# Will this change to a Trainium2 kernel pass its check?

The kernel runs 3 model parts in a row (pe, gru, lumina) on the 8 cores of one Trainium2 chip. It is written with Tile and Bass and kept as a source tree under src/, which a build step joins into one file. The check builds it, runs it in the instruction-level simulator with the race detector on, and compares the outputs with a reference. The source before the change passes.

## The change

~~~diff
--- a/src/gru/layer.py
+++ b/src/gru/layer.py
@@ -27,5 +27,5 @@
     steps.run(k, g, entry.spread, entry.last, between)
     tables.use(k, tables.ATTENTION)
     late = output.rows(k, g, 4, 2, 0, [(k.dve, g.mul_n[5])], sb.g_y1[:, 1])
-    return g, late, lambda: output.rows(k, g, 0, 4, 2, [(k.act, g.sig_z[5])], sb.g_y1[:, 0])
+    return g, late, lambda: output.rows(k, g, 0, 4, 3, [], sb.g_y1[:, 0])
 
--- a/src/gru/plan.py
+++ b/src/gru/plan.py
@@ -5,20 +5,20 @@
 ROWS = (
     ("g_w_in", W0, (P, 6, 2304), BF, "down", "gru"),
     ("g_w_back", W0 + 27648, (P, 6, 2304), BF, "down", "gru"),
-    ("g_w_o", W0 + 55296, (P, 6, 768), BF, "down", "gru_out"),
+    ("g_w_o", W0 + 55296, (P, 6, 768), BF, "down", "l_wo"),
     ("g_h", G0, (P, 2, 192), F32, "down", "gru"),
     ("g_hb", G0 + 1536, (P, 192), BF, "down", "gru"),
     ("g_hT", G0 + 1920, (P, 6, 7, 32), BF, "down", "gru_out"),
     ("g_xT", G0 + 4608, (P, 6, 6, 32), BF, "down", "gru_out"),
     ("g_b_in", G0 + 6912, (1, 2304), BF, "down", "gru"),
-    ("g_b_o", G0 + 11520, (1, 768), BF, "down", "gru_out"),
+    ("g_b_o", G0 + 11520, (1, 768), BF, "down", "l_wo"),
     ("g_r", A0 + 25856, (P, 192), F32, "gru", "gru"),
     ("g_z", A0 + 26624, (P, 192), F32, "gru", "gru"),
     ("g_xn", A0 + 34688, (P, 2, 192), F32, "gru", "gru"),
     ("g_u", A0 + 28160, (P, 192), F32, "gru", "gru"),
     ("g_t", A0 + 28928, (P, 192), F32, "gru", "gru"),
     ("g_n", A0 + 29696, (P, 192), F32, "gru", "gru"),
-    ("g_hC", A0 + 33536, (P, 6, 6, 16), BF, "gru", "gru_out"),
-    ("g_y1", A0 + 30464, (P, 2, 768), BF, "gru", "l_in"),
+    ("g_hC", A0 + 33536, (P, 6, 6, 16), BF, "gru", "l_wo"),
+    ("g_y1", A0 + 30464, (P, 2, 768), BF, "gru", "l_wo"),
 )
 
--- a/src/lumina/layer.py
+++ b/src/lumina/layer.py
@@ -1,7 +1,7 @@
 from src.common import tables
 from src.common.warm import warm
 from src.lumina import attention, enter, load, mlp, mod, output, project
-BANK_SPARE = 7
+BANK_SPARE = 2
 def prefetch_early(k):
     for key, out, in_ in load.projection_weights(k):
         k.stream.push(key, out, in_, [(k.pe, k.up_done[7])])
@@ -14,8 +14,7 @@
         self.batch, self.mark = enter.load_angles(k), None
     def make(self, k):
         self.mark = enter.tables(k, self.batch)
-def heads(k, angles):
-    ones = enter.blank(k)
+def heads(k, angles, ones):
     warm(k, BANK_SPARE, 8)
     h = enter.spread(k, mod.gains(k))
     turns, v = project.run(k, h, angles, ones)
--- a/src/lumina/mlp.py
+++ b/src/lumina/mlp.py
@@ -23,7 +23,7 @@
         k.dve.after(k.act, silu[j])
         hid[j] = k.dve.mark(nc.vector.tensor_mul(sb.l_hid[:, j], sb.l_sg[:, j % 2], up))
     return hid
-def run(k, x2_mark, sent):
+def run(k, x2_mark):
     nc, sb = k.nc, k.sb
     hid = hidden(k)
     k.stream.wait(k.pe, "l_down")
@@ -35,7 +35,7 @@
         for j in range(HC):
             k.pe.after(k.dve, hid[j])
             inst = nc.tensor.matmul(ps, lhsT=sb.l_w_down[:, j, m * P : (m + 1) * P], rhs=sb.l_hid[:, j], start=(j == 0), stop=(j == HC - 1))
-        spreads.append(reduce.spread(k, m, ps, k.pe.mark(inst), sent))
+        spreads.append(reduce.spread(k, m, ps, k.pe.mark(inst)))
     reduce.exchange(k, "ff", spreads, "h2")
     ff, mark = reduce.total(k, "ff", BANK_SUM, [])
     gate = mod.vector(k, GATE_M, 0, KC).unsqueeze(2).broadcast_to([P, KC, OWN])
--- a/src/lumina/output.py
+++ b/src/lumina/output.py
@@ -18,7 +18,7 @@
             k.pe.after(*spreads[m - 4])
         nc.tensor.matmul(ps, lhsT=sb.l_w_o[:, 0, cols], rhs=sb.l_mix[:, 0], start=True, stop=False)
         mark = k.pe.mark(nc.tensor.matmul(ps, lhsT=sb.l_w_o[0:64, 1, cols], rhs=sb.l_mix[0:64, 1], start=False, stop=True))
-        spreads.append(reduce.spread(k, m, ps, mark, 0))
+        spreads.append(reduce.spread(k, m, ps, mark))
     reduce.exchange(k, "att", spreads, "nall")
 def finish(k, x_mark):
     nc, sb = k.nc, k.sb
--- a/src/lumina/plan.py
+++ b/src/lumina/plan.py
@@ -58,12 +58,10 @@
     ("l_y", V0 + 29696, (P, 12, 32), BF, "l_down", "end"),
     ("l_yn", V0 + 30464, (32, 1536), BF, "l_down", "end"),
 )
-HEADS_USE = (
-    "k_mats", "k_eps", "k_minus", "v_cols", "l_mod", "l_g1", "l_g2", "l_nall", "l_hT", "l_cosT", "l_sinT",
-    "l_sq", "l_rs", "l_ln", "l_qg", "l_t1", "l_t2", "l_qa", "l_ka", "l_va", "l_PT", "l_lnr", "l_rl", "l_m2", "l_mix", "l_send", "l_recv", "l_w_qkv",
-    "l_w_o", "l_w_gate", "l_w_up", "l_w_down",
+MIDDLE_USE = (
+    "k_mats", "k_eps", "pe_y0", "g_w_o", "g_hC", "g_b_o", "g_y1", "l_mod", "l_g2", "l_recv", "l_x2", "l_xT", "l_x2b", "l_c", "l_sq2", "l_rstd",
+    "l_h2", "l_h2all",
 )
-MIDDLE_USE = ("k_mats", "k_eps", "l_mod", "l_g2", "l_recv", "l_x2", "l_xT", "l_x2b", "l_c", "l_sq2", "l_rstd", "l_h2", "l_h2all")
 TAIL_USE = (
     "k_mats", "l_mod", "l_recv", "l_x2", "l_h2all", "l_w_gate", "l_w_up", "l_w_down", "l_sg", "l_hid", "l_send", "l_c2", "l_y", "l_yn",
 )
--- a/src/lumina/reduce.py
+++ b/src/lumina/reduce.py
@@ -1,14 +1,14 @@
 from src.lumina.config import KC, OWN
-def spread(k, m, ps, mark, free):
+def spread(k, m, ps, mark):
     dst, src = k.sb.l_send[:, :, m], ps.rearrange("p (s t) -> p s t", t=OWN)
     line, copy = ((k.act, k.nc.scalar.copy), (k.dve, k.nc.vector.tensor_copy))[m % 2]
     line.after(k.pe, mark)
-    k.x.departed(line, free)
+    k.x.departed(line, k.send_free)
     return line, line.mark(copy(dst, src))
 def exchange(k, key, spreads, behind):
     for line, mark in spreads[-2:]:
         k.pool.after(line, mark)
-    k.x.scatter(key, k.sb.l_recv[:, :, :], k.sb.l_send[:, :, :, :].rearrange("p s m t -> p s (m t)"), (k.pool, behind))
+    k.send_free = k.x.scatter(key, k.sb.l_recv[:, :, :], k.sb.l_send[:, :, :, :].rearrange("p s m t -> p s (m t)"), (k.pool, behind))
 def total(k, key, bank, free):
     ps = k.sb.bank(bank)[:, 0 : KC * OWN]
     k.x.arrived(k.pe, key)
--- a/src/main.py
+++ b/src/main.py
@@ -16,7 +16,7 @@
         self.pe, self.act, self.dve = Line(tc, nc.tensor, "pe"), Line(tc, nc.scalar, "act"), Line(tc, nc.vector, "dve")
         self.pool, self.sp = Line(tc, nc.gpsimd, "pool"), Line(tc, nc.sync, "sp")
         self.stream, self.x = Stream(tc, self.sp), Exchange(tc, nc)
-        self.up_done = {}
+        self.up_done, self.send_free = {}, 0
         self.sb = Arena(tc.nc, [*consts.ROWS, *vectors.ROWS, *pe_plan.ROWS, *gru_plan.ROWS, *lumina_plan.ROWS])
         consts.name_matrices(self.sb)
 def input_shard_spec():
--- a/src/pe/plan.py
+++ b/src/pe/plan.py
@@ -40,7 +40,7 @@
     ("pe_h2", A0 + 15360, (P, 8, 160), BF, "wo", "up"),
     ("pe_rstd", A0 + 17920, (P, 2, 160), F32, "wo", "wo"),
     ("pe_hid", A0 + 29184, (P, 32, 160), BF, "up", "down"),
-    ("pe_y0", A0 + 19200, (P, 8, 160), BF, "down", "gru_out"),
+    ("pe_y0", A0 + 19200, (P, 8, 160), BF, "down", "l_wo"),
     ("pe_y0n", A0 + 21760, (P, 2, 1024), BF, "down", "gru_out"),
 )
 
--- a/src/schedule.py
+++ b/src/schedule.py
@@ -18,26 +18,28 @@
         angles = lumina.Angles(k)
         g, late, early = gru.run(k, entry)
         x = enter.norm_and_send(k, g, late)
+        ones = enter.blank(k)
         wide, narrow = mlp.rows(k, y)
+        k.pe.after(k.dve, narrow)
+        angles.make(k)
         k.x.arrived(k.pool, "nall")
         y0.send(k, 0, 128, sb.pe_y0n[:, 0], (k.act, wide))
         y0.send(k, 128, 32, sb.pe_y0n[0:32, 1], (k.dve, narrow))
+        lumina.prefetch_late(k)
+        lumina.heads(k, angles.mark, ones)
+        y0.arrived(k, k.sp)
+    with passage(k, "middle", plan.MIDDLE_USE, (y1,)):
         y1.send(k, 64, 32, sb.g_y1[0:32, 1], (k.act, late))
-        y1.send(k, 0, 64, sb.g_y1[0:64, 0], (k.act, early()))
-        angles.make(k)
-    with passage(k, "heads", plan.HEADS_USE, (y0, y1)):
-        lumina.prefetch_late(k)
-        lumina.heads(k, angles.mark)
+        first = early()
+        y1.send(k, 0, 64, sb.g_y1[0:64, 0], (k.act, first))
+        k.pe.after(k.act, first)
+        x2 = lumina.middle(k, x)
         y1.arrived(k, k.sp)
-        y0.arrived(k, k.sp)
-    y1.store(k, k.outs[1], 6, 0)
-    with passage(k, "middle", plan.MIDDLE_USE):
-        x2 = lumina.middle(k, x)
-        sent = k.x.sent
         k.x.arrived(k.sp, "h2")
     y0.store(k, k.outs[0], 10, 0)
+    y1.store(k, k.outs[1], 6, 0)
     with passage(k, "tail", plan.TAIL_USE, (y2,)):
-        rows = mlp_of_lumina.run(k, x2, sent)
+        rows = mlp_of_lumina.run(k, x2)
         y2.send(k, 0, 32, sb.l_yn[:, :], *rows)
         k.x.departed(k.pool, k.x.sent)
         y2.arrived(k, k.sp)
~~~

## Review

The change moves the early output rows of the GRU into a middle passage and drops the heads passage. What order of passages and sends does src/schedule.py hold before the change?

~~~text
$ cat -n src/schedule.py | sed -n '1,60p'
1	from concourse import mybir
2	from src.common.results import Rows
3	from src.common.sections import passage, trunk
4	from src.gru import layer as gru
5	from src.lumina import enter, plan
6	from src.lumina import layer as lumina
7	from src.lumina import mlp as mlp_of_lumina
8	from src.pe import layer as pe
9	from src.pe import mlp
10	def run(k):
11	    with k.tc.manual_schedule(engines={mybir.EngineType.SP}):
12	        stages(k)
13	def stages(k):
14	    sb = k.sb
15	    y0, y1, y2 = Rows(k, "y0", 160, 1024), Rows(k, "y1", 96, 768), Rows(k, "y2", 32, 1536)
16	    with trunk(k, "trunk"):
17	        y, entry = pe.run(k)
18	        angles = lumina.Angles(k)
19	        g, late, early = gru.run(k, entry)
20	        x = enter.norm_and_send(k, g, late)
21	        wide, narrow = mlp.rows(k, y)
22	        k.x.arrived(k.pool, "nall")
23	        y0.send(k, 0, 128, sb.pe_y0n[:, 0], (k.act, wide))
24	        y0.send(k, 128, 32, sb.pe_y0n[0:32, 1], (k.dve, narrow))
25	        y1.send(k, 64, 32, sb.g_y1[0:32, 1], (k.act, late))
26	        y1.send(k, 0, 64, sb.g_y1[0:64, 0], (k.act, early()))
27	        angles.make(k)
28	    with passage(k, "heads", plan.HEADS_USE, (y0, y1)):
29	        lumina.prefetch_late(k)
30	        lumina.heads(k, angles.mark)
31	        y1.arrived(k, k.sp)
32	        y0.arrived(k, k.sp)
33	    y1.store(k, k.outs[1], 6, 0)
34	    with passage(k, "middle", plan.MIDDLE_USE):
35	        x2 = lumina.middle(k, x)
36	        sent = k.x.sent
37	        k.x.arrived(k.sp, "h2")
38	    y0.store(k, k.outs[0], 10, 0)
39	    with passage(k, "tail", plan.TAIL_USE, (y2,)):
40	        rows = mlp_of_lumina.run(k, x2, sent)
41	        y2.send(k, 0, 32, sb.l_yn[:, :], *rows)
42	        k.x.departed(k.pool, k.x.sent)
43	        y2.arrived(k, k.sp)
44	    y2.store(k, k.outs[2], 2, 0)
~~~

The schedule showed a Rows object per result with send, arrived and store. What semaphores, queues and engine waits do Rows.send, Rows.arrived and Rows.store use in src/common/results.py?

~~~text
$ cat -n src/common/results.py | sed -n '1,70p'
1	from src.common.names import BF, CORES
2	RUN = 2048
3	class Rows:
4	    def __init__(self, k, name, rows, width):
5	        self.name, self.pieces = name, []
6	        self.buf = k.nc.dram_tensor(f"rows_{name}", [CORES, rows, width], BF)
7	        self.got = k.tc.alloc_semaphore(f"got_{name}")
8	    def send(self, k, at, n, src, *ready):
9	        key = f"{self.name}_{at}"
10	        for line, mark in ready:
11	            k.pool.after(line, mark)
12	        k.x.send(key, self.buf[:, at : at + n, :], src, repeat="R p f -> S R p f")
13	        self.pieces.append(key)
14	    def arrived(self, k, line):
15	        for key in self.pieces:
16	            k.x.arrived(line, key)
17	        line.e.clobber_nop([line.e.lower_ap(self.buf[:, :, :])])
18	        line.e.nop().then_inc(self.got, 1)
19	    def store(self, k, out, blocks, first):
20	        n = CORES * 16
21	        dst = out[first * n : (first + blocks) * n, :].rearrange("(i c b) d -> i c (b d)", c=CORES, b=16)
22	        src = self.buf[:, 16 * first : 16 * (first + blocks), :].rearrange("c (i b) d -> i c (b d)", b=16)
23	        for i in range(blocks):
24	            k.nc.sync.dma_start(out=dst[i], in_=src[i], cond=k.pid < 1, max_dma_last_dim=RUN)
~~~

The change moves the y0 and y1 sends behind other work and keeps a send count on k. Which files and lines of src/ name the exchange, its scatter, arrived and departed, and its counts?

~~~text
$ grep -rnE 'class |\.scatter\(|departed|\.sent\b|x\.arrived|send_free' src
src/main.py:11:class Kern:
src/pe/norm.py:5:class Norm:
src/pe/output.py:28:        k.x.arrived(k.pe, f"mix{j}")
src/pe/layer.py:10:class Loads:
src/pe/layer.py:44:    k.x.arrived(k.sp, "mix2")
src/pe/layer.py:62:        k.x.departed(line, k.x.sent)
src/pe/project.py:29:class Chunks:
src/pe/attention.py:9:class State:
src/pe/attention.py:60:        k.x.scatter(f"mix{j}", sb.pe_mixall[:, :, own : own + each], sb.pe_mix[:, :, own : own + each])
src/gru/layer.py:16:class Entry:
src/gru/steps.py:7:class Steps:
src/schedule.py:22:        k.x.arrived(k.pool, "nall")
src/schedule.py:36:        sent = k.x.sent
src/schedule.py:37:        k.x.arrived(k.sp, "h2")
src/schedule.py:42:        k.x.departed(k.pool, k.x.sent)
src/common/arena.py:16:class Arena:
src/common/lines.py:1:class Line:
src/common/lines.py:19:class Batch:
src/common/stream.py:2:class Stream:
src/common/results.py:3:class Rows:
src/common/results.py:16:            k.x.arrived(line, key)
src/common/rope.py:2:class Tables:
src/common/rope.py:25:class Turn:
src/common/exchange.py:1:class Exchange:
src/common/exchange.py:4:        self.left, self.sent = tc.alloc_semaphore("exchange_left"), 0
src/common/exchange.py:11:        self.sent += self.nc.gpsimd.remote_dma_broadcast_local_sem_inc
src/common/exchange.py:13:        return self.sent
src/common/exchange.py:23:    def departed(self, line, sent):
src/common/softmax.py:2:class Pass:
src/build.py:43:class Module:
src/build.py:112:            self.edit(n.lineno, line.index(n.name.encode(), line.index(b"class " if isinstance(n, ast.ClassDef) else b"def ", n.col_offset) + 4), n.name, self.prefix + n.name)
src/lumina/reduce.py:6:    k.x.departed(line, free)
src/lumina/reduce.py:11:    k.x.scatter(key, k.sb.l_recv[:, :, :], k.sb.l_send[:, :, :, :].rearrange("p s m t -> p s (m t)"), (k.pool, behind))
src/lumina/reduce.py:14:    k.x.arrived(k.pe, key)
src/lumina/layer.py:9:    k.x.arrived(k.sp, "nall")
src/lumina/layer.py:12:class Angles:
src/lumina/mlp.py:8:    k.x.arrived(k.pe, "h2")
src/lumina/mod.py:41:    k.x.arrived(k.dve, "mod")
src/lumina/enter.py:57:        k.x.arrived(line, "nall")
~~~

Results.py shows that send goes through k.x.send on the pool engine. Which semaphores and thresholds do send, scatter, arrived and departed use in src/common/exchange.py?

~~~text
$ cat -n src/common/exchange.py | sed -n '1,50p'
1	class Exchange:
2	    def __init__(self, tc, nc):
3	        self.tc, self.nc = tc, nc
4	        self.left, self.sent = tc.alloc_semaphore("exchange_left"), 0
5	        self.came = {}
6	    def send(self, key, dst, src, behind=None, **pattern):
7	        if behind:
8	            self.arrived(*behind)
9	        sem = self.tc.alloc_semaphore(f"came_{key}")
10	        self.nc.gpsimd.remote_dma_broadcast_einops(dst, src, sem, self.left, **pattern)
11	        self.sent += self.nc.gpsimd.remote_dma_broadcast_local_sem_inc
12	        self.came[key] = (sem, 16)
13	        return self.sent
14	    def gather(self, key, dst, src, behind=None):
15	        return self.send(key, dst, src, behind, repeat="R p f -> S p R f")
16	    def scatter(self, key, dst, src, behind=None):
17	        return self.send(key, dst, src, behind, rearrange="R p S f -> S p R f")
18	    def arrived(self, line, key):
19	        sem, value = self.came[key]
20	        if line.seen.get(key, 0) < value:
21	            line.e.wait_ge(sem, value)
22	            line.seen[key] = value
23	    def departed(self, line, sent):
24	        if line.seen.get("left", 0) < sent:
25	            line.e.wait_ge(self.left, sent)
26	            line.seen["left"] = sent
~~~

The diff changes BANK_SPARE and the heads function in src/lumina/layer.py. What is the complete order of the lumina stages and of their prefetches in that file?

~~~text
$ cat -n src/lumina/layer.py | sed -n '1,50p'
1	from src.common import tables
2	from src.common.warm import warm
3	from src.lumina import attention, enter, load, mlp, mod, output, project
4	BANK_SPARE = 7
5	def prefetch_early(k):
6	    for key, out, in_ in load.projection_weights(k):
7	        k.stream.push(key, out, in_, [(k.pe, k.up_done[7])])
8	def prefetch_late(k):
9	    k.x.arrived(k.sp, "nall")
10	    for key, out, in_ in load.mlp_weights(k):
11	        k.stream.push(key, out, in_, [(k.pe, k.down_done)])
12	class Angles:
13	    def __init__(self, k):
14	        self.batch, self.mark = enter.load_angles(k), None
15	    def make(self, k):
16	        self.mark = enter.tables(k, self.batch)
17	def heads(k, angles):
18	    ones = enter.blank(k)
19	    warm(k, BANK_SPARE, 8)
20	    h = enter.spread(k, mod.gains(k))
21	    turns, v = project.run(k, h, angles, ones)
22	    return output.partials(k, attention.run(k, turns, v))
23	def middle(k, x):
24	    x2 = output.finish(k, x)
25	    tables.use(k, tables.SILU)
26	    return x2
~~~

The plan rows of lumina share the arena with the GRU rows whose lifetimes the change stretches to l_wo. Which offsets and lifetimes do the rows of src/lumina/plan.py hold?

~~~text
$ cat -n src/lumina/plan.py | sed -n '1,75p'
1	from src.common.names import BF, F32, P
2	from src.pe.plan import A0
3	W0 = 68608
4	V0 = 4096
5	L0, L1 = A0, A0 + 29184 + 18048
6	ROWS = (
7	    ("l_w_qkv", W0, (P, 12, 576), BF, "down", "l_qkv"),
8	    ("l_w_o", W0 + 13824, (P, 2, 1536), BF, "down", "l_wo"),
9	    ("l_w_mod0", A0 + 29184, (P, 12, 640), BF, "wo", "wo"),
10	    ("l_w_mod3", A0 + 44544, (P, 12, 128), BF, "wo", "wo"),
11	    ("l_w_mod1", 4096, (P, 12, 256), BF, "att", "wo"),
12	    ("l_w_mod2", A0 + 20736, (P, 12, 128), BF, "wo", "wo"),
13	    ("l_w_gate", W0 + 47616, (P, 12, 512), BF, "gru", "l_ff"),
14	    ("l_w_up", W0 + 59904, (P, 12, 512), BF, "gru", "l_ff"),
15	    ("l_w_down", W0 + 72192, (P, 4, 1536), BF, "gru", "l_down"),
16	    ("l_silu", 3264, (P, 12), BF, "start", "wo"),
17	    ("l_modown", 3296, (P, 9), F32, "start", "gru"),
18	    ("l_mod", 3360, (P, 8, 9), F32, "start", "end"),
19	    ("l_g1", 3648, (P, 12), F32, "start", "end"),
20	    ("l_g2", 3712, (P, 12), F32, "start", "end"),
21	    ("l_th", 3776, (P, 12), F32, "start", "gru"),
22	    ("l_c0", 3872, (P, 12), F32, "start", "gru"),
23	    ("l_n", L0, (P, 768), BF, "l_in", "l_in"),
24	    ("l_nT", L0 + 1536, (P, 6, 32), BF, "l_in", "l_in"),
25	    ("l_nall", L0 + 7680, (P, 8, 6, 32), BF, "up", "l_in"),
26	    ("l_xT", L1, (P, 6, 32), BF, "l_in", "l_wo"),
27	    ("l_angx", W0 + 84480, (P, 8, 2, 32, 2), BF, "gru", "l_in"),
28	    ("l_angn", W0 + 86528, (P, 2, 2, 32), BF, "gru", "l_in"),
29	    ("l_cosT", W0 + 86784, (P, 256), BF, "gru", "l_qkv"),
30	    ("l_sinT", W0 + 87296, (P, 256), BF, "gru", "l_qkv"),
31	    ("l_recv", V0, (P, 8, 384), BF, "l_in", "l_down"),
32	    ("l_h2all", V0 + 6144, (P, 8, 12, 32), BF, "l_in", "l_ff"),
33	    ("l_hT", V0 + 12288, (P, 12, 256), BF, "l_in", "l_qkv"),
34	    ("l_sq", V0 + 18432, (P, 3, 256), BF, "l_qkv", "l_qkv"),
35	    ("l_rs", V0 + 19968, (P, 3, 256), F32, "l_qkv", "l_qkv"),
36	    ("l_ln", V0 + 23040, (P, 3, 256), F32, "l_qkv", "l_qkv"),
37	    ("l_qg", V0 + 26112, (P, 3, 256), BF, "l_qkv", "l_qkv"),
38	    ("l_t1", V0 + 27648, (P, 3, 256), BF, "l_qkv", "l_qkv"),
39	    ("l_t2", V0 + 29184, (P, 3, 256), BF, "l_qkv", "l_qkv"),
40	    ("l_qa", V0 + 30720, (P, 3, 256), BF, "l_in", "l_att"),
41	    ("l_ka", V0 + 32256, (P, 3, 256), BF, "l_in", "l_att"),
42	    ("l_va", V0 + 33792, (P, 2, 3, 128), BF, "l_in", "l_att"),
43	    ("l_PT", V0 + 35328, (P, 3, 2, 256), BF, "l_att", "l_att"),
44	    ("l_lnr", V0 + 38400, (P, 2, 256), F32, "l_att", "l_att"),
45	    ("l_rl", V0 + 40448, (P, 2, 256), F32, "l_att", "l_att"),
46	    ("l_m2", V0 + 42496, (P, 6), BF, "l_att", "l_att"),
47	    ("l_mix", V0 + 42528, (P, 2, 256), BF, "l_att", "l_wo"),
48	    ("l_send", V0 + 43552, (P, 8, 12, 32), BF, "l_wo", "l_down"),
49	    ("l_x2", V0 + 18432, (P, 12, 32), F32, "l_wo", "l_down"),
50	    ("l_x2b", V0 + 19968, (P, 12, 32), BF, "l_wo", "l_wo"),
51	    ("l_c", V0 + 20736, (P, 12, 32), F32, "l_wo", "l_wo"),
52	    ("l_sq2", V0 + 22272, (P, 12, 32), BF, "l_wo", "l_wo"),
53	    ("l_rstd", V0 + 23040, (P, 2, 32), F32, "l_wo", "l_wo"),
54	    ("l_h2", V0 + 23296, (P, 12, 32), BF, "l_wo", "l_wo"),
55	    ("l_hid", V0 + 24064, (P, 4, 256), BF, "l_ff", "l_down"),
56	    ("l_sg", V0 + 26112, (P, 2, 256), F32, "l_ff", "l_ff"),
57	    ("l_c2", V0 + 28160, (P, 12, 32), F32, "l_down", "l_down"),
58	    ("l_y", V0 + 29696, (P, 12, 32), BF, "l_down", "end"),
59	    ("l_yn", V0 + 30464, (32, 1536), BF, "l_down", "end"),
60	)
61	HEADS_USE = (
62	    "k_mats", "k_eps", "k_minus", "v_cols", "l_mod", "l_g1", "l_g2", "l_nall", "l_hT", "l_cosT", "l_sinT",
63	    "l_sq", "l_rs", "l_ln", "l_qg", "l_t1", "l_t2", "l_qa", "l_ka", "l_va", "l_PT", "l_lnr", "l_rl", "l_m2", "l_mix", "l_send", "l_recv", "l_w_qkv",
64	    "l_w_o", "l_w_gate", "l_w_up", "l_w_down",
65	)
66	MIDDLE_USE = ("k_mats", "k_eps", "l_mod", "l_g2", "l_recv", "l_x2", "l_xT", "l_x2b", "l_c", "l_sq2", "l_rstd", "l_h2", "l_h2all")
67	TAIL_USE = (
68	    "k_mats", "l_mod", "l_recv", "l_x2", "l_h2all", "l_w_gate", "l_w_up", "l_w_down", "l_sg", "l_hid", "l_send", "l_c2", "l_y", "l_yn",
69	)
~~~

The lumina plan uses W0 = 68608 and V0 = 4096, with A0 from src/pe/plan.py. With what W0 and G0 are the rows of src/gru/plan.py placed?

~~~text
$ cat -n src/gru/plan.py | sed -n '1,30p'
1	from src.common.names import BF, F32, P
2	from src.pe.plan import A0
3	W0 = 4096
4	G0 = A0 + 29184 + 10240
5	ROWS = (
6	    ("g_w_in", W0, (P, 6, 2304), BF, "down", "gru"),
7	    ("g_w_back", W0 + 27648, (P, 6, 2304), BF, "down", "gru"),
8	    ("g_w_o", W0 + 55296, (P, 6, 768), BF, "down", "gru_out"),
9	    ("g_h", G0, (P, 2, 192), F32, "down", "gru"),
10	    ("g_hb", G0 + 1536, (P, 192), BF, "down", "gru"),
11	    ("g_hT", G0 + 1920, (P, 6, 7, 32), BF, "down", "gru_out"),
12	    ("g_xT", G0 + 4608, (P, 6, 6, 32), BF, "down", "gru_out"),
13	    ("g_b_in", G0 + 6912, (1, 2304), BF, "down", "gru"),
14	    ("g_b_o", G0 + 11520, (1, 768), BF, "down", "gru_out"),
15	    ("g_r", A0 + 25856, (P, 192), F32, "gru", "gru"),
16	    ("g_z", A0 + 26624, (P, 192), F32, "gru", "gru"),
17	    ("g_xn", A0 + 34688, (P, 2, 192), F32, "gru", "gru"),
18	    ("g_u", A0 + 28160, (P, 192), F32, "gru", "gru"),
19	    ("g_t", A0 + 28928, (P, 192), F32, "gru", "gru"),
20	    ("g_n", A0 + 29696, (P, 192), F32, "gru", "gru"),
21	    ("g_hC", A0 + 33536, (P, 6, 6, 16), BF, "gru", "gru_out"),
22	    ("g_y1", A0 + 30464, (P, 2, 768), BF, "gru", "l_in"),
23	)
~~~

In gru/layer.py early now passes bank 3 and an empty wait list in place of bank 2 with sig_z[5]. Which banks, matmul operands and copies does src/gru/output.py use for the rows and what does it wait for?

~~~text
$ cat -n src/gru/output.py | sed -n '1,50p'
1	from src.common.names import P
2	from src.gru.config import FIRST_BLOCK, KC, SEQ, UNITS
3	def rows(k, g, first, steps, bank, free, out):
4	    nc, sb = k.nc, k.sb
5	    n, x0 = steps * SEQ, SEQ * (FIRST_BLOCK + first)
6	    ps = sb.bank(bank, 2)[0:n]
7	    for line, mark in free:
8	        k.pe.after(line, mark)
9	    k.pe.after(k.dve, g.compact[first + steps - 1])
10	    for i in range(8):
11	        k.stream.wait(k.pe, f"g_w_o{i}")
12	    for at, width in ((0, 512), (512, 256)):
13	        cols = slice(at, at + width)
14	        for c in range(KC):
15	            lhs = sb.g_hC[:, c, first : first + steps].rearrange("p s b -> p (s b)")
16	            nc.tensor.matmul(ps[:, cols], lhsT=lhs, rhs=sb.g_w_o[:, c, cols], start=(c == 0), stop=False)
17	        for c in range(at // P, (at + width) // P):
18	            nc.tensor.matmul(ps[:, c * P : (c + 1) * P], lhsT=sb.pe_y0[:, c, x0 : x0 + n], rhs=sb.k_ident[:, :], start=False, stop=False)
19	        inst = nc.tensor.matmul(ps[:, cols], lhsT=sb.k_ones[0:1, 0:n], rhs=sb.g_b_o[:, cols], start=False, stop=True)
20	    k.act.after(k.pe, k.pe.mark(inst))
21	    return k.act.mark(nc.scalar.copy(out[0:n], ps[:, 0:UNITS]))
~~~

Layer.py calls output.partials at the end of heads and output.finish at the start of middle. Which banks and waits do these functions hold in src/lumina/output.py, and on which engines?

~~~text
$ cat -n src/lumina/output.py | sed -n '1,70p'
1	from src.common import norm
2	from src.common.names import ALU, P
3	from src.common.warm import warm
4	from src.lumina import mod, reduce
5	from src.lumina.config import GATE_A, KC, OWN, SHIFT_M, TOKENS, WIDTH, XC
6	BANKS, BANK_SUM, BANKS_NORM, BANK_SPARE = (0, 1, 2, 6), 7, (3, 4), 5
7	def partials(k, mixed):
8	    nc, sb = k.nc, k.sb
9	    spreads = []
10	    for h in range(3):
11	        k.pe.after(k.dve, mixed[h])
12	    for i in range(2):
13	        k.stream.wait(k.pe, f"l_w_o{i}")
14	    for m in range(KC):
15	        ps = sb.bank(BANKS[m % 4])[:, 0:TOKENS]
16	        cols = slice(m * P, (m + 1) * P)
17	        if m >= 4:
18	            k.pe.after(*spreads[m - 4])
19	        nc.tensor.matmul(ps, lhsT=sb.l_w_o[:, 0, cols], rhs=sb.l_mix[:, 0], start=True, stop=False)
20	        mark = k.pe.mark(nc.tensor.matmul(ps, lhsT=sb.l_w_o[0:64, 1, cols], rhs=sb.l_mix[0:64, 1], start=False, stop=True))
21	        spreads.append(reduce.spread(k, m, ps, mark, 0))
22	    reduce.exchange(k, "att", spreads, "nall")
23	def finish(k, x_mark):
24	    nc, sb = k.nc, k.sb
25	    warm(k, BANK_SPARE, 20)
26	    att, mark = reduce.total(k, "att", BANK_SUM, [])
27	    gate = mod.vector(k, GATE_A, 0, KC).unsqueeze(2).broadcast_to([P, KC, OWN])
28	    k.dve.after(k.pe, mark)
29	    k.dve.chain(nc.vector.tensor_mul(sb.l_x2[:, :, :], att, gate))
30	    twice = sb.l_xT[:, :, :].rearrange("p c t -> p (c t)").unsqueeze(1).broadcast_to([P, 2, XC * OWN])
31	    x2 = sb.l_x2[:, :, :].rearrange("p (two c) t -> p two (c t)", two=2)
32	    k.dve.after(k.act, x_mark)
33	    k.dve.mark(nc.vector.tensor_tensor(out=sb.l_x2b[:, :, :].rearrange("p (two c) t -> p two (c t)", two=2), in0=x2, in1=twice, op=ALU.add))
34	    x2_mark = k.dve.mark(nc.vector.tensor_tensor(out=x2, in0=x2, in1=twice, op=ALU.add))
35	    h2 = norm.short_norm(
36	        k, x2_mark, sb.l_x2[:, :, :], sb.l_x2b[:, :, :], sb.l_c[:, :, :], sb.l_sq2[:, :, :], sb.l_rstd[:, 1], sb.l_rstd[:, 0], KC, OWN, WIDTH,
37	        sb.k_eps[:, 1:2], BANKS_NORM, sb.l_h2[:, :, :], sb.l_g2[:, :], mod.vector(k, SHIFT_M, 0, KC), lambda i: warm(k, BANK_SPARE, (3, 5)[i]),
38	    )
39	    k.pool.after(k.dve, h2)
40	    k.x.gather("h2", sb.l_h2all[:, :, :, :].rearrange("p r c t -> p r (c t)"), sb.l_h2[:, :, :].rearrange("p c t -> p (c t)"), (k.pool, "att"))
41	    warm(k, BANK_SPARE, 16)
42	    return x2_mark
~~~

Heads loses its call of enter.blank, and schedule.py adds a wait of the PE on narrow before angles.make. Which banks, tiles and engine waits do blank, tables, spread and norm_and_send use in src/lumina/enter.py?

~~~text
$ cat -n src/lumina/enter.py | sed -n '1,80p'
1	from src.common import consts, norm, rope
2	from src.common.lines import Batch
3	from src.common.names import ALU, P
4	from src.lumina import load, mod
5	from src.lumina.config import EPS, KC, SHIFT_A, XC
6	BANK_X, BANK_N, BANK_ANGLES = 5, 6, 7
7	def turn(k, rows, mark, bank, out, copier):
8	    ps = k.sb.bank_bf(bank)[:, 0 : XC * 32]
9	    k.pe.after(*mark)
10	    for c in range(XC):
11	        inst = k.nc.tensor.transpose(ps[:, c * 32 : (c + 1) * 32], rows[:, c * P : (c + 1) * P], k.sb.k_ident[0:32, 0:32])
12	    copier.after(k.pe, k.pe.mark(inst))
13	    copy = k.nc.scalar.copy if copier is k.act else k.nc.vector.tensor_copy
14	    return copier.mark(copy(out.rearrange("p c t -> p (c t)"), ps))
15	def norm_and_send(k, g, rows_mark):
16	    nc, sb = k.nc, k.sb
17	    y = sb.g_y1[0:32, 1]
18	    k.dve.after(k.act, rows_mark)
19	    for i in range(2):
20	        inst = nc.vector.bn_stats(sb.v_st[0:32, 0, i], y[:, 384 * i : 384 * i + 384])
21	    k.dve.chain(inst)
22	    stats = k.dve.mark(nc.vector.bn_aggr(sb.v_mv[0:32, 0], sb.v_st[0:32, 0].rearrange("p a b -> p (a b)")))
23	    rs = sb.v_rs[0:32, 0:1]
24	    k.pool.after(k.dve, stats)
25	    k.pool.chain(nc.gpsimd.tensor_scalar_add(rs, sb.v_mv[0:32, 0, 1:2], EPS))
26	    root = k.pool.mark(consts.inverse_root(k, rs, 1, 32))
27	    k.dve.after(k.pool, root)
28	    k.dve.after(k.dve, stats)
29	    n = k.dve.mark(nc.vector.tensor_scalar(out=sb.l_n[0:32, :], in0=y, scalar1=sb.v_mv[0:32, 0, 0:1], scalar2=rs, op0=ALU.subtract, op1=ALU.mult))
30	    k.pe.after(k.act, g.heads[6])
31	    k.pe.after(k.dve, g.tails[6])
32	    x = turn(k, y, (k.act, rows_mark), BANK_X, sb.l_xT[:, :, :], k.act)
33	    k.pool.after(k.dve, turn(k, sb.l_n[0:32, :], (k.dve, n), BANK_N, sb.l_nT[:, :, :], k.dve))
34	    k.x.gather("nall", sb.l_nall[:, :, :, :].rearrange("p r c t -> p r (c t)"), sb.l_nT[:, :, :].rearrange("p c t -> p (c t)"), (k.pool, "mod"))
35	    return x
36	def load_angles(k):
37	    batch = Batch(k.tc, "l_angles")
38	    k.pool.after(k.pe, k.down_done)
39	    load.angles(k, batch)
40	    return batch
41	def tables(k, batch):
42	    sb = k.sb
43	    batch.done(k.pool)
44	    angles = rope.Tables(sb.l_angx, BANK_ANGLES)
45	    angles.add(k, [(sb.l_angn[:, i], out[:, :].rearrange("p (c s b) -> p s c b", s=2, b=16)) for i, out in enumerate((sb.l_cosT, sb.l_sinT))])
46	    return angles.copied
47	def blank(k):
48	    nc, sb = k.nc, k.sb
49	    nc.vector.memset(sb.l_qa[64:128, :, :], 0.0)
50	    nc.vector.memset(sb.l_ka[64:128, :, :], 1.0)
51	    return k.dve.mark(nc.vector.memset(sb.l_va[:, :, :, :], 1.0))
52	def spread(k, gains):
53	    sb, marks = k.sb, []
54	    k.act.after(k.dve, gains)
55	    k.dve.after(k.dve, gains)
56	    for line in (k.dve, k.act):
57	        k.x.arrived(line, "nall")
58	    for c in range(KC):
59	        dst = sb.l_hT[:, c].rearrange("p (r t) -> p r t", t=32)
60	        line = (k.dve, k.act)[c % 2]
61	        marks.append((line, norm.affine(k, line, dst, sb.l_nall[:, :, c % XC], sb.l_g1[:, c : c + 1], mod.vector(k, SHIFT_A, c))))
62	    return marks
~~~

Still open are banks 3 and 4 in early and the exchange_left count with send_free below later sends. Which bank numbers do the lumina files use?

~~~text
$ grep -rnE 'BANK|bank\(|bank_bf\(|warm\(|Pass\(' src/lumina
src/lumina/reduce.py:13:    ps = k.sb.bank(bank)[:, 0 : KC * OWN]
src/lumina/output.py:6:BANKS, BANK_SUM, BANKS_NORM, BANK_SPARE = (0, 1, 2, 6), 7, (3, 4), 5
src/lumina/output.py:15:        ps = sb.bank(BANKS[m % 4])[:, 0:TOKENS]
src/lumina/output.py:25:    warm(k, BANK_SPARE, 20)
src/lumina/output.py:26:    att, mark = reduce.total(k, "att", BANK_SUM, [])
src/lumina/output.py:37:        sb.k_eps[:, 1:2], BANKS_NORM, sb.l_h2[:, :, :], sb.l_g2[:, :], mod.vector(k, SHIFT_M, 0, KC), lambda i: warm(k, BANK_SPARE, (3, 5)[i]),
src/lumina/output.py:41:    warm(k, BANK_SPARE, 16)
src/lumina/layer.py:4:BANK_SPARE = 7
src/lumina/layer.py:19:    warm(k, BANK_SPARE, 8)
src/lumina/mlp.py:4:BANKS_GATE, BANKS_UP, BANKS_DOWN, BANK_SUM, BANKS_ROWS = (0, 2), (1, 6), (3, 4, 5, 7), 0, (1, 2)
src/lumina/mlp.py:12:        gate, up = sb.bank(BANKS_GATE[j % 2])[:, 0:TOKENS], sb.bank(BANKS_UP[j % 2])[:, 0:TOKENS]
src/lumina/mlp.py:32:        ps = sb.bank(BANKS_DOWN[m % 4])[:, 0:TOKENS]
src/lumina/mlp.py:40:    ff, mark = reduce.total(k, "ff", BANK_SUM, [])
src/lumina/mlp.py:46:    low, high = (sb.bank_bf(b)[0:32] for b in BANKS_ROWS)
src/lumina/project.py:4:BANKS_MEAN, BANKS_V = (3, 4, 5), (6, 7)
src/lumina/project.py:15:    ps = sb.bank(i)[:, 0:TOKENS]
src/lumina/project.py:26:    ms = sb.bank(BANKS_MEAN[i])[:, 0:TOKENS]
src/lumina/project.py:29:    m = norm.root(k, BANKS_MEAN[i], TOKENS, mean, 1, sb.k_eps[:, 1:2], sb.l_ln[:, i], sb.l_rs[:, i])
src/lumina/project.py:32:    return k.dve.mark(nc.vector.scalar_tensor_tensor(out=sb.l_qg[:, i], in0=sb.bank(i)[:, 0:TOKENS], scalar=vectors.col(k, gain), in1=sb.l_rs[:, i], op0=ALU.mult, op1=ALU.mult))
src/lumina/project.py:35:    ps = sb.bank(BANKS_V[t])[:, 0:192]
src/lumina/mod.py:4:BANK = 7
src/lumina/mod.py:25:        inst = nc.tensor.matmul(sb.bank(BANK)[:, j : j + 1], lhsT=w[:, c, at * P : (at + 1) * P], rhs=sb.l_silu[:, c : c + 1], start=(c == 0), stop=(c == KC - 1))
src/lumina/mod.py:36:    k.pool.after(k.dve, read := k.dve.mark(nc.vector.tensor_add(sb.l_modown[:, :], sb.bank(BANK)[:, 0:9], vectors.col(k, "lumina_b_mod", 0, 9))))
src/lumina/enter.py:6:BANK_X, BANK_N, BANK_ANGLES = 5, 6, 7
src/lumina/enter.py:8:    ps = k.sb.bank_bf(bank)[:, 0 : XC * 32]
src/lumina/enter.py:32:    x = turn(k, y, (k.act, rows_mark), BANK_X, sb.l_xT[:, :, :], k.act)
src/lumina/enter.py:33:    k.pool.after(k.dve, turn(k, sb.l_n[0:32, :], (k.dve, n), BANK_N, sb.l_nT[:, :, :], k.dve))
src/lumina/enter.py:44:    angles = rope.Tables(sb.l_angx, BANK_ANGLES)
src/lumina/attention.py:5:BANKS_MAX, BANK_ROWS, BANKS_SCORE, BANKS_OUT, BANK_SPARE = (3, 4, 5), (6,), (0, 1, 2), (3, 4, 5), 7
src/lumina/attention.py:12:        ps = sb.bank(BANKS_MAX[h])
src/lumina/attention.py:17:    warm(k, BANK_SPARE, 3)
src/lumina/attention.py:18:    ring = softmax.Pass(BANK_ROWS)
src/lumina/attention.py:22:        ps = sb.bank(BANKS_SCORE[h])
src/lumina/attention.py:31:            done[h] = softmax.value_unit(k, sb.bank(BANKS_OUT[h])[:, 0:TOKENS], sb.l_va[:, t, h], sb.l_PT[:, h, t], probs[h], t == 0, t == TILES - 1)
src/lumina/attention.py:32:    warm(k, BANK_SPARE, 8)
src/lumina/attention.py:39:            inst = softmax.log(k, sb.l_lnr[mine, slot], sb.bank(BANKS_OUT[h])[sums, 0:TOKENS])
src/lumina/attention.py:46:            mixed[h] = k.dve.mark(nc.vector.tensor_mul(sb.l_mix[mine, h // 2], sb.bank(BANKS_OUT[h])[mine, 0:TOKENS], sb.l_rl[mine, slot]))
~~~

The bank grep showed attention's BANKS_OUT 3, 4, 5 read at attention.py lines 39 and 46, with mixed marked on DVE, on which partials waits. Does attention.py order the PE behind each read of banks 3 and 4 before early writes them?

~~~text
$ cat -n src/lumina/attention.py | sed -n '7,52p'
7	    nc, sb = k.nc, k.sb
8	    maxima, rows, probs, done = {}, {}, {}, {}
9	    k.pe.after(k.dve, turns[2].done)
10	    k.pe.after(k.act, v)
11	    for h in range(HEADS):
12	        ps = sb.bank(BANKS_MAX[h])
13	        for t in range(TILES):
14	            inst = nc.tensor.matmul(ps[:, t * TOKENS : (t + 1) * TOKENS], lhsT=sb.l_qa[:, h, t * P : (t + 1) * P], rhs=sb.l_ka[:, h], start=True, stop=True)
15	        k.dve.after(k.pe, k.pe.mark(inst))
16	        maxima[h] = k.dve.mark(nc.vector.reduce_max(out=sb.l_m2[:, 2 * h : 2 * h + 2], in_=ps.rearrange("p (t n) -> p t n", t=TILES), axis=AXIS.X))
17	    warm(k, BANK_SPARE, 3)
18	    ring = softmax.Pass(BANK_ROWS)
19	    for h in range(HEADS):
20	        rows[h] = softmax.max_rows(k, sb.l_m2[:, 2 * h : 2 * h + 2], maxima[h], TILES, ring, sb.l_qa[64:65, h])
21	    for h in range(HEADS):
22	        ps = sb.bank(BANKS_SCORE[h])
23	        k.pe.after(k.dve, rows[h])
24	        for t in range(TILES):
25	            inst = nc.tensor.matmul(ps[:, t * TOKENS : (t + 1) * TOKENS], lhsT=sb.l_ka[:, h, t * P : (t + 1) * P], rhs=sb.l_qa[:, h], start=True, stop=True)
26	        k.act.after(k.pe, k.pe.mark(inst))
27	        probs[h] = k.act.mark(nc.scalar.activation(out=sb.l_PT[:, h].rearrange("p t n -> p (t n)"), in_=ps, func=ACT.Exp, scale=SCALE))
28	    for h in range(HEADS):
29	        k.pe.after(k.dve, maxima[h])
30	        for t in range(TILES):
31	            done[h] = softmax.value_unit(k, sb.bank(BANKS_OUT[h])[:, 0:TOKENS], sb.l_va[:, t, h], sb.l_PT[:, h, t], probs[h], t == 0, t == TILES - 1)
32	    warm(k, BANK_SPARE, 8)
33	    mixed = {}
34	    for group in ((0, 1), (2,)):
35	        slot = group[0] // 2
36	        for h in group:
37	            mine, sums = softmax.halves(h == 1)
38	            k.act.after(k.pe, done[h])
39	            inst = softmax.log(k, sb.l_lnr[mine, slot], sb.bank(BANKS_OUT[h])[sums, 0:TOKENS])
40	        k.act.chain(inst)
41	        rows = slice(0, 64 * len(group))
42	        k.dve.after(k.act, k.act.mark(softmax.inverse(k, sb.l_rl[rows, slot], sb.l_lnr[rows, slot])))
43	        for h in group:
44	            mine = softmax.halves(h == 1)[0]
45	            k.dve.after(k.pe, done[h])
46	            mixed[h] = k.dve.mark(nc.vector.tensor_mul(sb.l_mix[mine, h // 2], sb.bank(BANKS_OUT[h])[mine, 0:TOKENS], sb.l_rl[mine, slot]))
47	    return mixed
~~~

Attention.py shows that mixed on DVE follows the ACT logs of banks 3 and 4, and partials waits for mixed on the PE, so early on banks 3 and 4 is ordered. The count on exchange_left stays open and is weighed as the main risk. Does the changed kernel pass the check, or does the partial count on exchange_left stop it?

## Verdict

1. The change puts heads into the trunk, moves both y1 sends and early to middle, and replaces the wait for every prior send with send_free.
2. Memory: g_w_o ends at 4096+55296+9216=68608, where l_w_qkv begins; l_send ends at 4096+43552+6144=53792, below g_w_o at 59392.
3. blank's memsets meet g_w_back; enter.py line 18 puts DVE behind the ACT copy of late, which output.py line 20 puts behind the PE.
4. Banks 3 and 4 of early: attention.py lines 40 to 46 order the ACT logs before mixed, and partials waits for mixed. The new wait on first protects finish.
5. exchange_left: exchange.py line 10 lets every send increment one semaphore, on which line 25 waits. Formerly the tail waited for the total after h2. Now ACT and DVE wait for the count at att, while two y1 sends and h2 follow on pool and can increment before that wait. No line read orders these increments. This weighs most: likely a semaphore race.

Forecast: semaphore race.

## The check

~~~text
tile_stack_pe_gru_lumina.py: 44 modules, 1729 lines
E   concourse.bass_interp.WorkerRaceCondition: Worker process crashed during simulation: 1 (exit code 1), 2 (exit code 1), 3 (exit code 1), 4 (exit code 1), 5 (exit code 1), 6 (exit code 1), 7 (exit code 1), 8 (exit code 1)
E   Worker 1 raised bass_rust.SemaphoreRace: Activation (I-4119) waits for semaphore $112 exchange_left >= 128, which can be met by Pool (I-3448) (incremented it to 80), Pool (I-3488) (incremented it to 96), Pool (I-3490) (incremented it to 112), Pool (I-3813) (incremented it to 128) and also by Pool (I-3813) (incremented it to 128), Pool (I-3820) (incremented it to 144), Pool (I-3844) (incremented it to 160), Pool (I-3933) (incremented it to 176): on hardware the wait may pass after either.
E   (The other workers' errors are in this exception's `raised`, and on stderr.)
1 failed
~~~

## Finding the cause

The run stopped on a SemaphoreRace: an ACT wait for exchange_left at 128 can be met by two sets of increments, one of which runs to 176. Do the other workers in check.log report the same wait, or also another semaphore or memory?

~~~text
$ grep -rnE 'SemaphoreRace|RaceCondition|PsumBank|can be met|conflict|[Ww]arning' check.log
30:bass_rust.SemaphoreRace: Activation (I-4119) waits for semaphore $112 exchange_left >= 128, which can be met by Pool (I-3448) (incremented it to 80), Pool (I-3488) (incremented it to 96), Pool (I-3490) (incremented it to 112), Pool (I-3813) (incremented it to 128) and also by Pool (I-3813) (incremented it to 128), P
44:bass_rust.SemaphoreRace: Activation (I-4119) waits for semaphore $112 exchange_left >= 128, which can be met by Pool (I-3448) (incremented it to 80), Pool (I-3488) (incremented it to 96), Pool (I-3490) (incremented it to 112), Pool (I-3813) (incremented it to 128) and also by Pool (I-3813) (incremented it to 128), P
58:bass_rust.SemaphoreRace: Activation (I-4119) waits for semaphore $112 exchange_left >= 128, which can be met by Pool (I-3448) (incremented it to 80), Pool (I-3488) (incremented it to 96), Pool (I-3490) (incremented it to 112), Pool (I-3813) (incremented it to 128) and also by Pool (I-3813) (incremented it to 128), P
72:bass_rust.SemaphoreRace: Activation (I-4119) waits for semaphore $112 exchange_left >= 128, which can be met by Pool (I-3448) (incremented it to 80), Pool (I-3488) (incremented it to 96), Pool (I-3490) (incremented it to 112), Pool (I-3813) (incremented it to 128) and also by Pool (I-3813) (incremented it to 128), P
86:bass_rust.SemaphoreRace: Activation (I-4119) waits for semaphore $112 exchange_left >= 128, which can be met by Pool (I-3448) (incremented it to 80), Pool (I-3488) (incremented it to 96), Pool (I-3490) (incremented it to 112), Pool (I-3813) (incremented it to 128) and also by Pool (I-3813) (incremented it to 128), P
100:bass_rust.SemaphoreRace: Activation (I-4119) waits for semaphore $112 exchange_left >= 128, which can be met by Pool (I-3448) (incremented it to 80), Pool (I-3488) (incremented it to 96), Pool (I-3490) (incremented it to 112), Pool (I-3813) (incremented it to 128) and also by Pool (I-3813) (incremented it to 128), 
114:bass_rust.SemaphoreRace: Activation (I-4119) waits for semaphore $112 exchange_left >= 128, which can be met by Pool (I-3448) (incremented it to 80), Pool (I-3488) (incremented it to 96), Pool (I-3490) (incremented it to 112), Pool (I-3813) (incremented it to 128) and also by Pool (I-3813) (incremented it to 128), 
128:bass_rust.SemaphoreRace: Activation (I-4119) waits for semaphore $112 exchange_left >= 128, which can be met by Pool (I-3448) (incremented it to 80), Pool (I-3488) (incremented it to 96), Pool (I-3490) (incremented it to 112), Pool (I-3813) (incremented it to 128) and also by Pool (I-3813) (incremented it to 128), 
142:E   concourse.bass_interp.WorkerRaceCondition: Worker process crashed during simulation: 1 (exit code 1), 2 (exit code 1), 3 (exit code 1), 4 (exit code 1), 5 (exit code 1), 6 (exit code 1), 7 (exit code 1), 8 (exit code 1)
[cut]
~~~

The message puts the wait at 128 on the ACT engine, and the diff gives spread the count send_free. Which lines of the changed src/lumina/mlp.py stand between the start of run and the first spread, so that the count can be taken there?

~~~text
$ cat -n src/lumina/mlp.py | sed -n '1,65p'
1	from src.common.names import ACT, P
2	from src.lumina import mod, reduce
3	from src.lumina.config import GATE_M, HC, KC, OWN, TOKENS
4	BANKS_GATE, BANKS_UP, BANKS_DOWN, BANK_SUM, BANKS_ROWS = (0, 2), (1, 6), (3, 4, 5, 7), 0, (1, 2)
5	def hidden(k):
6	    nc, sb = k.nc, k.sb
7	    silu, hid = {}, {}
8	    k.x.arrived(k.pe, "h2")
9	    for key in ("l_gate", "l_up"):
10	        k.stream.wait(k.pe, key)
11	    for j in range(HC):
12	        gate, up = sb.bank(BANKS_GATE[j % 2])[:, 0:TOKENS], sb.bank(BANKS_UP[j % 2])[:, 0:TOKENS]
13	        k.pe.after(k.act, silu.get(j - 2))
14	        for c in range(KC):
15	            inst = nc.tensor.matmul(gate, lhsT=sb.l_w_gate[:, c, j * P : (j + 1) * P], rhs=sb.l_h2all[:, :, c], start=(c == 0), stop=(c == KC - 1))
16	        k.act.after(k.pe, k.pe.mark(inst))
17	        k.act.after(k.dve, hid.get(j - 2))
18	        silu[j] = k.act.mark(nc.scalar.activation(out=sb.l_sg[:, j % 2], in_=gate, func=ACT.Silu))
19	        k.pe.after(k.dve, hid.get(j - 2))
20	        for c in range(KC):
21	            inst = nc.tensor.matmul(up, lhsT=sb.l_w_up[:, c, j * P : (j + 1) * P], rhs=sb.l_h2all[:, :, c], start=(c == 0), stop=(c == KC - 1))
22	        k.dve.after(k.pe, k.pe.mark(inst))
23	        k.dve.after(k.act, silu[j])
24	        hid[j] = k.dve.mark(nc.vector.tensor_mul(sb.l_hid[:, j], sb.l_sg[:, j % 2], up))
25	    return hid
26	def run(k, x2_mark):
27	    nc, sb = k.nc, k.sb
28	    hid = hidden(k)
29	    k.stream.wait(k.pe, "l_down")
30	    spreads = []
31	    for m in range(KC):
32	        ps = sb.bank(BANKS_DOWN[m % 4])[:, 0:TOKENS]
33	        if m >= 4:
34	            k.pe.after(*spreads[m - 4])
35	        for j in range(HC):
36	            k.pe.after(k.dve, hid[j])
37	            inst = nc.tensor.matmul(ps, lhsT=sb.l_w_down[:, j, m * P : (m + 1) * P], rhs=sb.l_hid[:, j], start=(j == 0), stop=(j == HC - 1))
38	        spreads.append(reduce.spread(k, m, ps, k.pe.mark(inst)))
39	    reduce.exchange(k, "ff", spreads, "h2")
40	    ff, mark = reduce.total(k, "ff", BANK_SUM, [])
41	    gate = mod.vector(k, GATE_M, 0, KC).unsqueeze(2).broadcast_to([P, KC, OWN])
42	    k.dve.after(k.pe, mark)
43	    k.dve.chain(nc.vector.tensor_mul(sb.l_c2[:, :, :], ff, gate))
44	    k.dve.after(k.dve, x2_mark)
45	    y = k.dve.mark(nc.vector.tensor_add(sb.l_y[:, :, :], sb.l_c2[:, :, :], sb.l_x2[:, :, :]))
46	    low, high = (sb.bank_bf(b)[0:32] for b in BANKS_ROWS)
47	    k.pe.after(k.dve, y)
48	    for c in range(KC):
49	        inst = nc.tensor.transpose((low, high)[c // 6][:, (c % 6) * P : (c % 6 + 1) * P], sb.l_y[:, c], sb.k_ident[:, :])
50	    turned, half = k.pe.mark(inst), KC * P // 2
51	    k.act.after(k.pe, turned)
52	    k.dve.after(k.pe, turned)
53	    return (
54	        (k.act, k.act.mark(nc.scalar.copy(sb.l_yn[:, 0:half], low[:, 0:half]))),
55	        (k.dve, k.dve.mark(nc.vector.tensor_copy(sb.l_yn[:, half : 2 * half], high[:, 0:half]))),
56	    )
~~~

The count send_free is set in main.py, read in reduce.spread and set in reduce.exchange by the diff. Does the changed tree hold any other line that sets or reads it, or that waits on departed?

~~~text
$ grep -rnE 'send_free|departed|x\.sent' src
src/main.py:19:        self.up_done, self.send_free = {}, 0
src/pe/layer.py:62:        k.x.departed(line, k.x.sent)
src/schedule.py:44:        k.x.departed(k.pool, k.x.sent)
src/common/exchange.py:23:    def departed(self, line, sent):
src/lumina/reduce.py:6:    k.x.departed(line, k.send_free)
src/lumina/reduce.py:11:    k.send_free = k.x.scatter(key, k.sb.l_recv[:, :, :], k.sb.l_send[:, :, :, :].rearrange("p s m t -> p s (m t)"), (k.pool, behind))
~~~

Every worker line shown in check.log names the same wait at 128, and the grep over src shows that send_free is set in reduce.py line 11 and main.py line 19 and read in reduce.py line 6. Does a count taken at the start of mlp.run, after the h2 send, cure the race on exchange_left?

The message names ACT I-4119 waiting for exchange_left >= 128. Reduce.py line 11 sets send_free to the count returned by the att scatter, and line 6 makes ACT and DVE wait for it in the tail. The change to that line set it off: the old code took k.x.sent after middle. Exchange.py line 10 gives every send the same semaphore. The trunk's sends bring the count to 128 with att (I-3813); the following y1 sends and the h2 gather bring it to 144, 160 and 176. Those three are issued on Pool before the tail and do not wait for this wait, so 128 can be met by them in place of I-3448, I-3488 and I-3490, which leaves the departure of earlier sends unproved.

~~~diff
--- a/src/lumina/mlp.py
+++ b/src/lumina/mlp.py
@@ -26,6 +26,7 @@
 def run(k, x2_mark):
     nc, sb = k.nc, k.sb
     hid = hidden(k)
+    k.send_free = k.x.sent
     k.stream.wait(k.pe, "l_down")
     spreads = []
     for m in range(KC):
--- a/src/lumina/reduce.py
+++ b/src/lumina/reduce.py
@@ -8,7 +8,7 @@
 def exchange(k, key, spreads, behind):
     for line, mark in spreads[-2:]:
         k.pool.after(line, mark)
-    k.send_free = k.x.scatter(key, k.sb.l_recv[:, :, :], k.sb.l_send[:, :, :, :].rearrange("p s m t -> p s (m t)"), (k.pool, behind))
+    k.x.scatter(key, k.sb.l_recv[:, :, :], k.sb.l_send[:, :, :, :].rearrange("p s m t -> p s (m t)"), (k.pool, behind))
 def total(k, key, bank, free):
     ps = k.sb.bank(bank)[:, 0 : KC * OWN]
     k.x.arrived(k.pe, key)
~~~

The check likely passes: the ACT and DVE waits then ask for 176, the sum of all sends issued before the tail's own ff scatter, and that scatter waits on Pool for marks of the last ACT and DVE spreads, so no later increment can stand in.

~~~text
tile_stack_pe_gru_lumina.py: 44 modules, 1730 lines
Relative error of output 0 in the simulator: 2.944e-03
Relative error of output 1 in the simulator: 3.911e-03
Relative error of output 2 in the simulator: 4.378e-03
1 passed
~~~

The fix was run again with one part left out at a time (lines of the changed kernel):
- src/lumina/mlp.py:29: not needed, the check passes without it.
- src/lumina/reduce.py:11: needed, the last part left.

What is left of the fix, which passes:

~~~diff
--- a/src/lumina/reduce.py
+++ b/src/lumina/reduce.py
@@ -8,7 +8,7 @@
 def exchange(k, key, spreads, behind):
     for line, mark in spreads[-2:]:
         k.pool.after(line, mark)
-    k.send_free = k.x.scatter(key, k.sb.l_recv[:, :, :], k.sb.l_send[:, :, :, :].rearrange("p s m t -> p s (m t)"), (k.pool, behind))
+    k.x.scatter(key, k.sb.l_recv[:, :, :], k.sb.l_send[:, :, :, :].rearrange("p s m t -> p s (m t)"), (k.pool, behind))
 def total(k, key, bank, free):
     ps = k.sb.bank(bank)[:, 0 : KC * OWN]
     k.x.arrived(k.pe, key)
~~~

## Why

In src/common/exchange.py every send increments the one semaphore exchange_left. The changed src/lumina/reduce.py stored the count returned by the att scatter, 128, in send_free, and spread waited for it in the tail. Two y1 sends and the h2 gather, issued after that scatter, raise the count to 176. The run raised SemaphoreRace: Activation I-4119 waits for 128, which two different sets of Pool increments can meet. With that assignment removed and send_free taken from k.x.sent in mlp.run the check passed; it also passed with the removal alone, where send_free stays 0 and spread does not wait on exchange_left. The runs do not isolate what keeps l_send safe then.

In these runs, spread's tail wait on exchange_left failed at a count with further sends already issued, while waiting for all sends issued so far, or not waiting there, passed.

Read before the verdict: src/schedule.py:1-60, src/common/results.py:1-70, src/common/exchange.py:1-50, src/lumina/layer.py:1-50, src/lumina/plan.py:1-75, src/gru/plan.py:1-30, src/gru/output.py:1-50, src/lumina/output.py:1-70, src/lumina/enter.py:1-80, src/lumina/attention.py:7-52.
